# Will this change to a Trainium2 kernel pass its check?

The kernel runs 3 model parts in a row (dcn, ernie, nllbd) on the 8 cores of one Trainium2 chip. It is written with Tile and Bass and kept as a source tree under src/, which a build step joins into one file. The check builds it, runs it in the instruction-level simulator with the race detector on, and compares the outputs with a reference. The source before the change passes.

## The change

~~~diff
--- a/src/common/exchange.py
+++ b/src/common/exchange.py
@@ -41,16 +41,8 @@
         self._full(plan, len(distances) * each, [landing], late)
     def gather_half(self, *pieces, late=3000):
         each = self._each(4 * len(pieces))
-        slots = [self.free.pop(0) for p in range(4)]
-        for arm in self.tc.SwitchCoreId(POOL, n=NODE):
-            rank = arm.logical % 8
-            moves = [(2 * p + rank % 2, dst(rank // 2), src, each) for p in range(4) for dst, src in pieces]
-            routes = [Route(arm, to) for to, *_ in moves]
-            engines = share([r.mask & self.engines for r in routes], [m[3] for m in moves])
-            self.c.remote_dma_fused([r.transfer(m[1], m[2], e, slots[rank // 2]) for r, m, e in zip(routes, moves, engines)], local_sem=self.sent)
-        for p in range(4):
-            self.c.wait_inc(slots[p], len(pieces) * each, acquire=[dst(p) for dst, _ in pieces], expected_ns=late)
-        self.reads += 4 * len(pieces) * each
+        plan = lambda rank: [(2 * p + rank % 2, dst(rank // 2), src, each) for p in range(4) for dst, src in pieces]
+        self._full(plan, 4 * len(pieces) * each, [dst(p) for p in range(4) for dst, _ in pieces], late)
     def finish(self):
         self.c.wait_inc(self.sent, self.reads, block_collective=True)
     def scatter(self, plan, count, landing, late=3500):
--- a/src/common/stream.py
+++ b/src/common/stream.py
@@ -2,7 +2,7 @@
 from concourse import mybir
 from src.common.spmd import span
 SLOT = 4 * 1024
-PIECE, FAST, CALM, SLOW, SEMS = 2048, 12, 5, 3, 17
+PIECE, FAST, CALM, SLOW, SEMS = 2048, 9, 5, 3, 13
 def pieces(dst, src):
     rows, width = dst.shape[1], 2 * math.prod(dst.shape[2:])
     n = max(1, PIECE // width)
--- a/src/dcn/cross.py
+++ b/src/dcn/cross.py
@@ -12,13 +12,14 @@
         x = k[f"dcn.x{i}{'op'[peer]}"]
         project(k, self.acc, range(c.KT), [(w, 0, x, c.KT)], first=not peer, last=bool(peer))
         k.stream.release(f"dcn.c{i}.{peer}")
-    def finish(self):
+    def finish(self, seen=lambda *_: None):
         k, i, acc, nc = self.k, self.i, self.acc, self.k.nc
         first, xo = k["dcn.x0o"], k[f"dcn.x{i}o"]
         out, tmp = k.new(f"dcn.x{i + 1}o"), k.new("dcn.tmp")
         for m in range(c.KT):
             bias = k.dcn_vec.col(f"c{i}", m)
             nc.vector.scalar_tensor_tensor(tmp[:, m, :], acc(m), bias, first[:, m, :], op0=ALU.add, op1=ALU.mult)
+            seen(xo[:, m, :], tmp[:, m, :])
         nc.vector.tensor_tensor(out[:], tmp[:], xo[:], op=ALU.add)
         if i < 2:
             k.exchange.swap([(k[f"dcn.x{i + 1}p"][:], out[:])])
--- a/src/dcn/load.py
+++ b/src/dcn/load.py
@@ -14,11 +14,14 @@
     v = {n: k.ins[f"dcn_b_{n}"] for n in ("c0", "c1", "c2", "d2", "d3", "n")}
     v |= {"g": k.ins["dcn_g_n"], "d1": k.ins["dcn_b_d1"]}
     k.dcn_vec = Vectors(k, "dcn.vec", [(n, [a], a.shape[0] // 128) for n, a in v.items()], engine)
-def turn(k, h):
+def turn(k, h, banks):
     tiles, out = [k[f"dcn.n{i}"] for i in range(3)], k.new(("dcn.x0o", "dcn.x0p")[h])
-    pt = k.arena.bank(4 + h, (128, c.KT, c.ROWS), BF16, name="turn")
-    for kt in range(c.KT):
-        for t, (n, at, *_) in zip(tiles, c.row_tiles(0)):
-            k.nc.tensor.transpose(pt[:, kt, at : at + n], t[:, h, kt :: c.KT], k.ident[:n, :n])
-    (k.nc.scalar.copy if h else k.nc.vector.tensor_copy)(out[:], pt[:])
+    n = c.KT // 2
+    pts = [k.arena.bank(b, (128, n, c.ROWS), BF16, name="turn") for b in banks]
+    for t, (rows, at, *_) in zip(tiles, c.row_tiles(0)):
+        for kt in range(c.KT):
+            to = pts[kt // n][:, kt % n, at : at + rows]
+            k.nc.tensor.transpose(to, t[:, h, kt :: c.KT], k.ident[:rows, :rows])
+    for i, copy in enumerate((k.nc.vector.tensor_copy, k.nc.scalar.copy)):
+        copy(out[:, n * i : n * (i + 1)], pts[i][:])
 
--- a/src/dcn/norm.py
+++ b/src/dcn/norm.py
@@ -4,15 +4,21 @@
 ALU = mybir.AluOpType
 ACT = mybir.ActivationFunctionType
 HALVES = (slice(0, c.KT // 2), slice(c.KT // 2, c.KT))
-def center(k, bank):
-    nc, x = k.nc, k["dcn.x3o"]
-    own, send, cen, sq = (k.new("dcn." + n) for n in ("stat.o", "stat.s", "cen", "sq"))
-    ps = norms.column_sums(k, bank, [x[:]], c.ROWS)
-    nc.scalar.activation(own[:, 0, :], ps[:], ACT.Identity, scale=-1.0 / c.HALF)
-    for blocks in HALVES:
-        nc.vector.tensor_tensor(cen[:, blocks], x[:, blocks], norms.over(own[:, 0, :], c.KT // 2), op=ALU.add)
-        nc.scalar.activation(sq[:, blocks], cen[:, blocks], ACT.Square)
-    nc.scalar.activation(send[:, 0, :], ps[:], ACT.Identity, scale=1.0 / c.HALF)
+class Mean:
+    def __init__(self, k, bank):
+        self.k, self.n, self.sum = k, 0, k.arena.bank(bank, (128, c.ROWS), name="stat")
+    def add(self, *terms):
+        for x in terms:
+            self.n += 1
+            self.k.nc.tensor.matmul(self.sum[:], lhsT=self.k.ones[:], rhs=x, start=self.n == 1, stop=self.n == 2 * c.KT)
+    def center(self):
+        k, nc, x = self.k, self.k.nc, self.k["dcn.x3o"]
+        own, send, cen, sq = (k.new("dcn." + n) for n in ("stat.o", "stat.s", "cen", "sq"))
+        nc.scalar.activation(own[:, 0, :], self.sum[:], ACT.Identity, scale=-1.0 / c.HALF)
+        for blocks in HALVES:
+            nc.vector.tensor_tensor(cen[:, blocks], x[:, blocks], norms.over(own[:, 0, :], c.KT // 2), op=ALU.add)
+            nc.scalar.activation(sq[:, blocks], cen[:, blocks], ACT.Square)
+        nc.scalar.activation(send[:, 0, :], self.sum[:], ACT.Identity, scale=1.0 / c.HALF)
 def variance(k, bank):
     ps = norms.column_sums(k, bank, [k["dcn.sq"][:]], c.ROWS)
     own, send = k["dcn.stat.o"], k["dcn.stat.s"]
@@ -22,9 +28,11 @@
 def finish(k):
     nc, cen = k.nc, k["dcn.cen"]
     both, r, t = k.new("dcn.small"), k.new("dcn.r"), k.new("dcn.t")
-    nc.vector.tensor_tensor(both[:, 0:2, :], k["dcn.stat.o"][:], k["dcn.stat.p"][:], op=ALU.add)
+    own, peer = k["dcn.stat.o"], k["dcn.stat.p"]
     d, var, sq = (both[:, i, :] for i in range(3))
-    nc.vector.scalar_tensor_tensor(sq, d, 0.5, d, op0=ALU.mult, op1=ALU.mult)
+    nc.vector.tensor_tensor(d, own[:, 0, :], peer[:, 0, :], op=ALU.add)
+    nc.scalar.activation(sq, d, ACT.Square, scale=0.5**0.5)
+    nc.vector.tensor_tensor(var, own[:, 1, :], peer[:, 1, :], op=ALU.add)
     nc.vector.tensor_tensor(var, var, sq, op=ALU.add)
     norms.rstd(k, sq, var, c.EPS, scale=0.5, out=r[:])
     nc.vector.scalar_tensor_tensor(t[:], norms.over(d, c.KT), -0.5, cen[:], op0=ALU.mult, op1=ALU.add)
--- a/src/ernie/qkv.py
+++ b/src/ernie/qkv.py
@@ -10,6 +10,12 @@
     _scaled(k, 0, k["dcn.yo"][:, :, 64:])
     k.kv_acc = Accumulators(k, [KV], c.TOK, 2)
     _kv(k, 0)
+    k.square_sum = k.arena.bank(STAT, (128, c.TOK), name="stat")
+    _add(k, 0)
+def _add(k, half):
+    for i in range(half * c.KT, (half + 1) * c.KT):
+        x = k["ernie.sq"][:, i, :]
+        k.nc.tensor.matmul(k.square_sum[:], lhsT=k.ones[:], rhs=x, start=i == 0, stop=i == 2 * c.KT - 1)
 def _scaled(k, half, x):
     gx, sq = (k[n][:, half * c.KT : (half + 1) * c.KT, :] for n in ("ernie.gx", "ernie.sq"))
     norms.gain_and_square(k, x, gx, sq, k.ernie_vec.gains("g_a", half * c.KT), busy=half == 1)
@@ -29,12 +35,12 @@
     own, copies, tmp = k.new("ernie.k"), k.new("ernie.qs"), k.new("ernie.rope")
     raw = k.kv_acc.tiles[0][:, 0:1, :]
     nc.scalar.copy(copies[:, 1, 0:1], raw)
-    ps = norms.column_sums(k, STAT, [k["ernie.sq"][:]], c.TOK)
+    _add(k, 1)
     rot = turned(k, copies[:, 1, 0:1], ROT[1])
-    norms.rstd(k, r[:], ps[:], c.EPS, scale=1.0 / (2 * c.HALF), more=[(rs[:], k.root[:])])
+    norms.rstd(k, r[:], k.square_sum[:], c.EPS, scale=1.0 / (2 * c.HALF), more=[(rs[:], k.root[:])])
     ahead = _query(k, 0)
+    nc.vector.tensor_tensor(tab[:], k["ernie.tab"][:], norms.over(rs[:], 2), op=ALU.mult)
     v = values(k, r)
-    nc.vector.tensor_tensor(tab[:], k["ernie.tab"][:], norms.over(rs[:], 2), op=ALU.mult)
     rope(k, own[:], raw, rot, tmp[:, 1, :, 0:1])
     k.stream.release("ernie.kv")
     keys, all_v = k["ernie.keys"], k["ernie.v"]
--- a/src/ernie/tables.py
+++ b/src/ernie/tables.py
@@ -23,7 +23,6 @@
     k.ernie_vec = Vectors(k, "ernie.vec", items, engine)
 def build(k, bank):
     nc = k.nc
-    k.ernie_vec.cast(bank)
     dup, n, tab = k.new("ernie.tab.d"), k["ernie.tab.n"], k.new("ernie.tab")
     pairs = n[:].rearrange("p a (f o) -> p (a f) o", o=1).broadcast_to([c.TILE, 4 * c.DIM // 2, 2])
     nc.vector.tensor_copy(dup[:].rearrange("p a (f o) -> p (a f) o", o=2), pairs)
--- a/src/schedule.py
+++ b/src/schedule.py
@@ -49,17 +49,17 @@
         for name in landing:
             k.new(name)
         shared = [k[n][:] for n in landing] + [k.y0[:, :], k.y1[:, :]]
+        load.vectors(k, nc.scalar)
         me, other = Core(nc.sync), Core(nc.scalar)
         x = load.tiles(k)
         load.fetch(k, x, 0, me, nc.sync)
         load.fetch(k, x, 1, other, nc.scalar)
-        load.vectors(k, nc.scalar)
         k.pipes = Pipes(tc)
         k.stream = Stream(tc, k.arena.sbuf_pool, k.arena.where["ring"], RING, nc.sync)
         dcn = dcn_plan.loads(ins, me)
         k.stream.follow(dcn)
         consts.build(k)
-        k.exchange = stack.enter_context(Exchange(tc, sems=29, shared=shared))
+        k.exchange = stack.enter_context(Exchange(tc, sems=26, shared=shared))
         norms.load_tables(k)
         stages(k, me, other)
 def stages(k, me, other):
@@ -67,6 +67,8 @@
         first_layer(k, me, other)
         early, late = ernie_config.EARLY, ernie_config.LATE
         qkv.own(k)
+        ernie_tables.build(k, 6)
+        warm.spin(k, 7, 20)
         qkv.peer(k)
         dcn_out.send(k, [4, 6, 7])
         k.nllbd_vec.cast(5)
@@ -99,10 +101,10 @@
             next(work, None)
 def first_layer(k, me, other):
     nc = k.nc
-    warm.spin(k, 7, 24)
-    load.turn(k, 0)
-    load.turn(k, 1)
-    both(cross.Layer(k, 0, [0, 1]), lambda: k.dcn_vec.cast(6))
+    warm.spin(k, 7, 28)
+    k.dcn_vec.cast(6)
+    load.turn(k, 0, [2, 3])
+    both(cross.Layer(k, 0, [0, 1]), lambda: load.turn(k, 1, [4, 5]))
     d1 = deep.First(k, [2, 3, 4, 5])
     d1.part(0)
     d1.part(1)
@@ -119,12 +121,12 @@
     k.stream.follow(ernie[3:] + nllbd[2:])
     c2 = cross.Layer(k, 2, [0, 1])
     c2.part(0)
-    ernie_tables.build(k, 6)
     c2.part(1)
-    c2.finish()
+    mean = norm.Mean(k, 2)
+    c2.finish(mean.add)
     second, h2 = deep.Own(k, "d2", k["dcn.h1o"], [4, 5], 2), k.new("dcn.h2o")
     second.product(0)
-    norm.center(k, 2)
+    mean.center()
     second.product(1)
     for bank in range(2):
         second.close(bank)
@@ -135,6 +137,7 @@
     third = deep.Own(k, "d3", h2, [0, 1, 2, 3], 1, "d3", "n")
     for m in range(dcn_config.KT):
         third.product(m)
+    k.ernie_vec.cast(6)
     for m in range(dcn_config.KT):
         third.close(m)
     norm.output(k, third.acc)
~~~

## Review

The diff drops the cast of ernie_vec from ernie_tables.build, moves build to after qkv.own and casts ernie_vec on bank 6 after the third product loop. This look reads src/schedule.py from line 36 to line 115: what stands before and after each moved statement there, and on which banks?

~~~text
$ cat -n src/schedule.py | sed -n '36,115p'
36	    fixed = [(n, s, d, STAGES[0], STAGES[-1]) for n, s, d in consts.BUFFERS]
37	    return ring + fixed + dcn_plan.BUFFERS + ernie_plan.BUFFERS + nllbd_plan.BUFFERS
38	def shards():
39	    return dcn_config.shards() | ernie_config.shards() | nllbd_config.shards()
40	def run(tc, ins, outs):
41	    nc = tc.nc
42	    k = Kernel(tc, ins, outs)
43	    with ExitStack() as stack:
44	        k.arena = Arena(tc, STAGES, buffers(), BESIDE)
45	        k.arena.open(stack)
46	        k.y0 = nc.dram_tensor("y0_rank0", [1024, 1024], BF16)
47	        k.y1 = nc.dram_tensor("y1_rank0", [768, 1024], BF16)
48	        landing = dcn_plan.SHARED + ernie_plan.SHARED + nllbd_plan.SHARED
49	        for name in landing:
50	            k.new(name)
51	        shared = [k[n][:] for n in landing] + [k.y0[:, :], k.y1[:, :]]
52	        me, other = Core(nc.sync), Core(nc.scalar)
53	        x = load.tiles(k)
54	        load.fetch(k, x, 0, me, nc.sync)
55	        load.fetch(k, x, 1, other, nc.scalar)
56	        load.vectors(k, nc.scalar)
57	        k.pipes = Pipes(tc)
58	        k.stream = Stream(tc, k.arena.sbuf_pool, k.arena.where["ring"], RING, nc.sync)
59	        dcn = dcn_plan.loads(ins, me)
60	        k.stream.follow(dcn)
61	        consts.build(k)
62	        k.exchange = stack.enter_context(Exchange(tc, sems=29, shared=shared))
63	        norms.load_tables(k)
64	        stages(k, me, other)
65	def stages(k, me, other):
66	    with k.tc.manual_schedule(engines={ET.PE, ET.Activation, ET.DVE, ET.Pool, ET.SP}):
67	        first_layer(k, me, other)
68	        early, late = ernie_config.EARLY, ernie_config.LATE
69	        qkv.own(k)
70	        qkv.peer(k)
71	        dcn_out.send(k, [4, 6, 7])
72	        k.nllbd_vec.cast(5)
73	        nllbd_tables.mask(k)
74	        steps(k.memory, 1)
75	        work = other_work(k, late)
76	        fill = lambda gap: [work[step]() for step in FILL.get(gap, ())]
77	        front(k, early, fill)
78	        layer.run(k, [4, 5, 6, 7], fill, lambda: stored_early(k), lambda: stored_late(k, fill))
79	        k.exchange.finish()
80	FILL = {
81	    "mo": ["attend"] * 2,
82	    "x1": ["attend"] * 2,
83	    "up": ["attend"],
84	    "pp": ["attend"] * 2,
85	    "over": ["attend"] * 2 + ["own"],
86	    "softmax 0": ["peer"],
87	    "m0": ["send x1"],
88	    "y0": ["norm"],
89	    "norm c": ["up 0", "up 1"],
90	    "m1": ["join 0 1", "up 2", "up 3"],
91	    "y1": ["join 2 3", "up 4"],
92	    "norm m": ["up 5"],
93	    "hid": ["join 4 5", "down 0", "down 1"],
94	    "end": ["send pp", "add"],
95	}
96	def steps(work, n=None):
97	    for _ in work if n is None else range(n):
98	        if n is not None:
99	            next(work, None)
100	def first_layer(k, me, other):
101	    nc = k.nc
102	    warm.spin(k, 7, 24)
103	    load.turn(k, 0)
104	    load.turn(k, 1)
105	    both(cross.Layer(k, 0, [0, 1]), lambda: k.dcn_vec.cast(6))
106	    d1 = deep.First(k, [2, 3, 4, 5])
107	    d1.part(0)
108	    d1.part(1)
109	    d1.finish()
110	    ernie_tables.fetch(k, other, nc.scalar)
111	    both(cross.Layer(k, 1, [0, 1]))
112	    deep.share(k, "d2", k["dcn.h1o"], [6, 7])
113	    nllbd_tables.vectors(k, nc.scalar)
114	    nllbd_tables.fetch(k, nc.scalar)
115	    ernie, nllbd = ernie_plan.loads(k.ins, me), nllbd_plan.loads(k.ins, me)
~~~

The diff also moves ernie_tables.build out of first_layer into stages and puts the ernie_vec cast in first_layer, after the third product loop. This look reads src/schedule.py from line 100 to line 170: in which order do the layers, their banks and the casts stand before the third product loop and after norm.output?

~~~text
$ cat -n src/schedule.py | sed -n '100,170p'
100	def first_layer(k, me, other):
101	    nc = k.nc
102	    warm.spin(k, 7, 24)
103	    load.turn(k, 0)
104	    load.turn(k, 1)
105	    both(cross.Layer(k, 0, [0, 1]), lambda: k.dcn_vec.cast(6))
106	    d1 = deep.First(k, [2, 3, 4, 5])
107	    d1.part(0)
108	    d1.part(1)
109	    d1.finish()
110	    ernie_tables.fetch(k, other, nc.scalar)
111	    both(cross.Layer(k, 1, [0, 1]))
112	    deep.share(k, "d2", k["dcn.h1o"], [6, 7])
113	    nllbd_tables.vectors(k, nc.scalar)
114	    nllbd_tables.fetch(k, nc.scalar)
115	    ernie, nllbd = ernie_plan.loads(k.ins, me), nllbd_plan.loads(k.ins, me)
116	    k.stream.depth = CALM
117	    k.stream.follow(nllbd[:2] + ernie[:3])
118	    k.stream.depth = SLOW
119	    k.stream.follow(ernie[3:] + nllbd[2:])
120	    c2 = cross.Layer(k, 2, [0, 1])
121	    c2.part(0)
122	    ernie_tables.build(k, 6)
123	    c2.part(1)
124	    c2.finish()
125	    second, h2 = deep.Own(k, "d2", k["dcn.h1o"], [4, 5], 2), k.new("dcn.h2o")
126	    second.product(0)
127	    norm.center(k, 2)
128	    second.product(1)
129	    for bank in range(2):
130	        second.close(bank)
131	        second.relu(bank, h2, "d2")
132	    norm.variance(k, 3)
133	    deep.share(k, "d3", h2, [6, 7])
134	    norm.finish(k)
135	    third = deep.Own(k, "d3", h2, [0, 1, 2, 3], 1, "d3", "n")
136	    for m in range(dcn_config.KT):
137	        third.product(m)
138	    for m in range(dcn_config.KT):
139	        third.close(m)
140	    norm.output(k, third.acc)
141	    k.memory = memory.run(k, [6, 7], [2, 3])
142	    steps(k.memory, 4)
143	def both(layer, between=lambda: None):
144	    layer.part(0)
145	    between()
146	    layer.part(1)
147	    layer.finish()
148	def other_work(k, part):
149	    out = oproj.Output(k, part, [0, 1])
150	    up, down = mlp.Up(k, part, [(2, 3), (0, 1)]), mlp.Down(k, part, [[0, 1, 2, 3]] * 2)
151	    def norm():
152	        norms.load_tables(k)
153	        oproj.peer(k, part, 2)
154	    def half(i):
155	        down.product(i)
156	        down.keep(i)
157	    def send():
158	        down.exchange()
159	        k.stream.release(*("ernie." + n for n in ("o", "gate", "up", "down")))
160	    def add():
161	        down.add()
162	        ernie_out.turn(k, part, [0, 1, 2, 3])
163	        k.done2 = ernie_out.send(k, part)
164	    work = {"attend": lambda: steps(k.attention, 1), "own": lambda: out.product(0), "peer": lambda: out.product(1)}
165	    work |= {"send x1": out.send, "norm": norm, "send pp": send, "add": add}
166	    work |= {f"up {g}": lambda g=g: up.product(g) for g in up.groups}
167	    work |= {f"join {g} {g + 1}": lambda g=g: up.join(g, g + 1) for g in up.groups[::2]}
168	    return work | {f"down {i}": lambda i=i: half(i) for i in range(2)}
169	def store(k, i, done, gathered, rows):
170	    body = lambda: k.nc.sync.dma_start(out=k.outs[i][rows, :], in_=gathered[rows, :])
~~~

The lines show ernie_tables.build(k, 6) at 122 in the old order, casts on bank 6, memory.run with [6, 7], and warm.spin on bank 7. The new build stands after qkv.own. This look reads src/ernie/qkv.py from the diff: which banks do own and peer hold, what is STAT, and where are ernie_vec gains and ernie.tab read?

~~~text
$ cat -n src/ernie/qkv.py | sed -n '1,75p'
1	from concourse import mybir
2	from src.common import norms
3	from src.common.matmul import Accumulators, blocked, project
4	from src.ernie import config as c
5	F32, BF16 = mybir.dt.float32, mybir.dt.bfloat16
6	ALU = mybir.AluOpType
7	KV, STAT, Q, ROT = 4, 5, (6, 7, 0, 1), (2, 3)
8	def own(k):
9	    k.new("ernie.gx"), k.new("ernie.sq")
10	    _scaled(k, 0, k["dcn.yo"][:, :, 64:])
11	    k.kv_acc = Accumulators(k, [KV], c.TOK, 2)
12	    _kv(k, 0)
13	def _scaled(k, half, x):
14	    gx, sq = (k[n][:, half * c.KT : (half + 1) * c.KT, :] for n in ("ernie.gx", "ernie.sq"))
15	    norms.gain_and_square(k, x, gx, sq, k.ernie_vec.gains("g_a", half * c.KT), busy=half == 1)
16	def _kv(k, half):
17	    w = k.stream.get("ernie.kv")[:, half].rearrange("p m k c -> p k m c")
18	    project(k, k.kv_acc, range(2), [(w, 0, k["ernie.gx"][:, half * c.KT :], c.KT)], first=half == 0, last=half == 1)
19	def _query(k, g):
20	    acc = Accumulators(k, [Q[g]], c.TOK, 2)
21	    w = [blocked(t[:]) for t in k.stream.both("ernie.q")]
22	    project(k, acc, range(2), [(w[h], 0, k["ernie.gx"][:, h * c.KT :], c.KT) for h in range(2)], column=2 * g)
23	    return acc.tiles[0][:]
24	def peer(k):
25	    nc = k.nc
26	    _scaled(k, 1, k["dcn.yp"][:])
27	    _kv(k, 1)
28	    r, rs, tab = k.new("ernie.r"), k.new("ernie.rs"), k.new("ernie.tabr")
29	    own, copies, tmp = k.new("ernie.k"), k.new("ernie.qs"), k.new("ernie.rope")
30	    raw = k.kv_acc.tiles[0][:, 0:1, :]
31	    nc.scalar.copy(copies[:, 1, 0:1], raw)
32	    ps = norms.column_sums(k, STAT, [k["ernie.sq"][:]], c.TOK)
33	    rot = turned(k, copies[:, 1, 0:1], ROT[1])
34	    norms.rstd(k, r[:], ps[:], c.EPS, scale=1.0 / (2 * c.HALF), more=[(rs[:], k.root[:])])
35	    ahead = _query(k, 0)
36	    v = values(k, r)
37	    nc.vector.tensor_tensor(tab[:], k["ernie.tab"][:], norms.over(rs[:], 2), op=ALU.mult)
38	    rope(k, own[:], raw, rot, tmp[:, 1, :, 0:1])
39	    k.stream.release("ernie.kv")
40	    keys, all_v = k["ernie.keys"], k["ernie.v"]
41	    k.exchange.gather_half(
42	        (lambda pair: keys[:, pair], own[:, 0]), (lambda pair: all_v[pair * c.KEYS : (pair + 1) * c.KEYS], v[:])
43	    )
44	    q = k.new("ernie.q")
45	    for g in range(4):
46	        raw, copy = ahead, copies[:, g % 2]
47	        nc.scalar.copy(copy, raw)
48	        ahead = _query(k, g + 1) if g < 3 else None
49	        rot = turned(k, copy, ROT[g % 2])
50	        out = q[:, :, 2 * g : 2 * g + 2, :].rearrange("p s h n -> p h s n")
51	        rope(k, out, raw, rot, tmp[:, g % 2])
52	    k.stream.release("ernie.q.0", "ernie.q.1")
53	def values(k, r):
54	    raw, v = k.new("ernie.vr"), k.new("ernie.vo")
55	    k.nc.vector.tensor_tensor(raw[:], k.kv_acc(1), r[:], op=ALU.mult)
56	    pt = k.arena.bank(STAT, (c.KEYS, c.KEY_TILES, c.DIM), BF16, name="turn")
57	    for t in range(c.KEY_TILES):
58	        k.nc.tensor.transpose(pt[:, t, :], raw[:, t * c.KEYS : (t + 1) * c.KEYS], k.ident[:])
59	    k.nc.scalar.copy(v[:], pt[:])
60	    return v
61	def turned(k, copy, bank):
62	    n = copy.shape[1]
63	    rot = k.arena.bank(bank, (128, n, c.TOK), F32, name="rot")
64	    for i in range(n):
65	        k.nc.tensor.matmul(rot[:, i, :], lhsT=k["ernie.turn"][:], rhs=copy[:, i, :], start=i == 0, stop=i == n - 1)
66	    return rot[:]
67	def rope(k, out, raw, rot, tmp):
68	    nc, tab, n = k.nc, k["ernie.tabr"], raw.shape[1]
69	    cos, sin = (norms.over(tab[:, i, :], n) for i in range(2))
70	    a, b = tmp[:, 0], tmp[:, 1]
71	    nc.vector.tensor_tensor(a, raw, cos, op=ALU.mult)
72	    nc.vector.tensor_tensor(b, rot, sin, op=ALU.mult)
73	    if len(out.shape) == 4:
74	        a, b = (x.rearrange("p h (s n) -> p h s n", n=c.ROWS) for x in (a, b))
75	    nc.vector.tensor_tensor(out, a, b, op=ALU.add)
~~~

The diff removes the cast from build in src/ernie/tables.py, and the schedule moves build behind qkv.own. This look reads that file: which tiles does build read and create, and on which engine and bank?

~~~text
$ cat -n src/ernie/tables.py | sed -n '1,60p'
1	import numpy as np
2	from concourse import mybir
3	from src.common.spmd import span
4	from src.common.stream import fetch as fetch_group
5	from src.common.vectors import Vectors
6	from src.ernie import config as c
7	BF16 = mybir.dt.bfloat16
8	ALU = mybir.AluOpType
9	def fetch(k, core, engine):
10	    n, tq = k.new("ernie.tab.n"), k.new("ernie.tq")
11	    moves = [
12	        (n[:, 2 * i + t, :], c.rows_of(k.ins[name], t * c.TILE, c.TILE, span(core.pair, 1)))
13	        for i, name in enumerate(("ernie_cos", "ernie_sin"))
14	        for t in range(2)
15	    ]
16	    rows = np.arange(c.HEADS * c.ROWS) % c.ROWS * c.STRIDE
17	    places = rows[None, :, None] + c.ROWS * c.STRIDE * np.arange(2) + np.arange(4)[:, None, None]
18	    table = k.nc.inline_tensor(places.astype(np.float32))
19	    moves.append((tq[:], table[span(core.pair, 1)].rearrange("o n e -> (o n) e")))
20	    fetch_group(k.tc, engine, k.tc.alloc_semaphore("ernie_tables"), moves, [n, tq])
21	    own, other = core.halves(c.HALF)
22	    items = [(n, [k.ins["ernie_" + n][span(at, c.HALF)] for at in (own, other)], c.KT) for n in ("g_a", "g_m")]
23	    k.ernie_vec = Vectors(k, "ernie.vec", items, engine)
24	def build(k, bank):
25	    nc = k.nc
26	    k.ernie_vec.cast(bank)
27	    dup, n, tab = k.new("ernie.tab.d"), k["ernie.tab.n"], k.new("ernie.tab")
28	    pairs = n[:].rearrange("p a (f o) -> p (a f) o", o=1).broadcast_to([c.TILE, 4 * c.DIM // 2, 2])
29	    nc.vector.tensor_copy(dup[:].rearrange("p a (f o) -> p (a f) o", o=2), pairs)
30	    pt = k.arena.bank(bank, (128, 4, c.TILE), BF16, name="turn")
31	    for i in range(4):
32	        nc.tensor.transpose(pt[:, i, :], dup[:, i, :], k.ident[: c.TILE, : c.TILE])
33	    nc.scalar.copy(tab[:].rearrange("p a (t n) -> p (a t) n", t=2), pt[:])
34	    rotation(k)
35	    tk, mask, tq = k.new("ernie.tk"), k.new("ernie.mask"), k["ernie.tq"]
36	    nc.gpsimd.iota(tk[:], pattern=[[1, 4], [c.STRIDE, c.KEYS]], base=0, channel_multiplier=0, allow_small_or_imprecise_dtypes=True)
37	    for e in range(2):
38	        nc.vector.tensor_scalar(mask[:, e], tk[:], tq[:, e : e + 1], c.NEG, op0=ALU.is_gt, op1=ALU.mult)
39	def rotation(k):
40	    nc, r = k.nc, k.new("ernie.turn")
41	    view = r[:].rearrange("p (f o) -> p f o", o=2)
42	    nc.gpsimd.memset(r[:], 0.0)
43	    for at, fill, base in ((0, -1.0, -1), (1, 1.0, 0)):
44	        nc.gpsimd.affine_select(
45	            out=view[:, :, at], in_=view[:, :, at], pattern=[[-2, 64]], compare_op=ALU.not_equal, fill=fill, base=base, channel_multiplier=1
46	        )
~~~

The diff moves load.vectors ahead of the fetches and moves the casts of dcn_vec and ernie_vec. This look follows the Vectors class imported by the changed load.py and tables.py: which tile, bank and engine does a cast use, and what does col or gains read?

~~~text
$ cat -n src/common/vectors.py | sed -n '1,60p'
1	from concourse import mybir
2	from src.common.stream import fetch
3	class Vectors:
4	    def __init__(self, k, name, items, engine):
5	        self.k, self.at, self.groups, moves = k, {}, [], []
6	        self.raw, self.tile = k.new(name + ".raw"), k.new(name + ".cols")
7	        self.short = k.new(name + ".short") if name + ".short" in k.arena.specs else None
8	        for key, views, m in items:
9	            if not self.groups or self.groups[-1][0] != m:
10	                self.groups.append([m, 0])
11	            g = len(self.groups) - 1
12	            self.at[key] = g, self.groups[g][1]
13	            for v in views:
14	                row = self.groups[g][1]
15	                moves.append((self.rows(g)[row : row + 1], v.rearrange("(o n) -> o n", o=1)))
16	                self.groups[g][1] += 1
17	        self.first = [0]
18	        for m, rows in self.groups:
19	            self.first.append(self.first[-1] + m * even(rows))
20	        fetch(k.tc, engine, k.tc.alloc_semaphore(name.replace(".", "_")), moves, [self.raw])
21	    def rows(self, g):
22	        at = 128 * sum(m for m, _ in self.groups[:g])
23	        return self.raw[:, at : at + 128 * self.groups[g][0]]
24	    def cast(self, bank):
25	        nc, n = self.k.nc, self.first[-1]
26	        pt = self.k.arena.bank(bank, (128, n), mybir.dt.bfloat16, name="turn")
27	        for g, (m, rows) in enumerate(self.groups):
28	            for b in range(m):
29	                at = self.first[g] + b * even(rows)
30	                nc.tensor.transpose(pt[:, at : at + rows], self.rows(g)[:rows, b::m], self.k.ident[:rows, :rows])
31	        for g, (m, rows) in enumerate(self.groups):
32	            blocks = slice(self.first[g], self.first[g + 1])
33	            tiles = [t[:, blocks].rearrange("p (m r) -> p m r", m=m)[:, :, :rows] for t in (pt, self.tile, self.short) if t]
34	            for out in tiles[1:]:
35	                nc.vector.tensor_copy(out, tiles[0])
36	    def place(self, key, index):
37	        g, row = self.at[key]
38	        view, b = divmod(index, self.groups[g][0])
39	        return self.first[g] + b * even(self.groups[g][1]) + row + view
40	    def col(self, key, index=0):
41	        i = self.place(key, index)
42	        return self.tile[:, i : i + 1]
43	    def gains(self, key, first):
44	        at, step = self.place(key, first), even(self.groups[self.at[key][0]][1])
45	        tile = lambda n: self.tile if n == 1 else self.short
46	        return lambda i, n: tile(n)[:, at + step * i : at + step * (i + n - 1) + 1 : step]
47	    def seed(self, accs, *keys):
48	        nc, ident = self.k.nc, self.k.ident
49	        for m in range(accs.blocks):
50	            for i, key in enumerate(keys):
51	                g, row = self.at[key]
52	                step, n = self.groups[g]
53	                pick = ident[:n, row : row + 1].broadcast_to([n, accs.used])
54	                start = i == 0 and accs.opens_bank(m)
55	                nc.tensor.matmul(accs(m), lhsT=self.rows(g)[:n, m::step], rhs=pick, start=start, stop=False)
56	def even(n):
57	    return n + n % 2
~~~

The diff replaces the private slots in gather_half by _full and drops the sems of Exchange from 29 to 26. This look reads src/common/exchange.py: how does _full take semaphores, how many does each caller consume, and who waits on them?

~~~text
$ cat -n src/common/exchange.py | sed -n '1,80p'
1	from concourse import mybir
2	from src.common.routes import ENGINES, NODE, Route, engines_in, share
3	CHIP = [list(range(8))]
4	POOL = [mybir.EngineType.Pool]
5	WIDE = 0xFFFF
6	class Exchange:
7	    def __init__(self, tc, sems, shared):
8	        self.tc, self.engines = tc, WIDE
9	        self.guard = tc.collective(replica_groups=CHIP, sems=sems, shared_outs=shared)
10	    def __enter__(self):
11	        self.c = self.guard.__enter__()
12	        self.sent, *self.free = self.c.sems
13	        self.reads = 0
14	        return self
15	    def __exit__(self, *args):
16	        return self.guard.__exit__(*args)
17	    def _send(self, slot, plan, done=None):
18	        for arm in self.tc.SwitchCoreId(POOL, n=NODE):
19	            moves = plan(arm.logical % 8)
20	            if not moves:
21	                continue
22	            routes = [Route(arm, to) for to, *_ in moves]
23	            scale = 2 if any(len(engines_in(r.mask)) < ENGINES for r in routes) and len({m[0] for m in moves}) == 1 else 1
24	            engines = share([r.mask & self.engines for r in routes], [m[3] // scale for m in moves])
25	            transfers = [r.transfer(m[1], m[2], e, slot) for r, m, e in zip(routes, moves, engines)]
26	            self.c.remote_dma_fused(transfers, local_sem=done)
27	    def _full(self, plan, used, landing, late):
28	        slot = self.free.pop(0)
29	        self._send(slot, plan, self.sent)
30	        self.c.wait_inc(slot, used, acquire=landing, expected_ns=late)
31	        self.reads += used
32	    def _each(self, n):
33	        return len(engines_in(self.engines)) // n
34	    def swap(self, pairs, late=3000):
35	        each = self._each(len(pairs))
36	        plan = lambda rank: [(rank ^ 1, dst, src, each) for dst, src in pairs]
37	        self._full(plan, each * len(pairs), [d for d, _ in pairs], late)
38	    def die(self, landing, source, distances, late=3000):
39	        each, first = self._each(len(distances)), distances[0]
40	        plan = lambda rank: [(rank ^ q, landing[:, q - first], source(rank, q), each) for q in distances]
41	        self._full(plan, len(distances) * each, [landing], late)
42	    def gather_half(self, *pieces, late=3000):
43	        each = self._each(4 * len(pieces))
44	        slots = [self.free.pop(0) for p in range(4)]
45	        for arm in self.tc.SwitchCoreId(POOL, n=NODE):
46	            rank = arm.logical % 8
47	            moves = [(2 * p + rank % 2, dst(rank // 2), src, each) for p in range(4) for dst, src in pieces]
48	            routes = [Route(arm, to) for to, *_ in moves]
49	            engines = share([r.mask & self.engines for r in routes], [m[3] for m in moves])
50	            self.c.remote_dma_fused([r.transfer(m[1], m[2], e, slots[rank // 2]) for r, m, e in zip(routes, moves, engines)], local_sem=self.sent)
51	        for p in range(4):
52	            self.c.wait_inc(slots[p], len(pieces) * each, acquire=[dst(p) for dst, _ in pieces], expected_ns=late)
53	        self.reads += 4 * len(pieces) * each
54	    def finish(self):
55	        self.c.wait_inc(self.sent, self.reads, block_collective=True)
56	    def scatter(self, plan, count, landing, late=3500):
57	        slot = self.free.pop(0)
58	        self._send(slot, plan)
59	        self.c.wait_inc(slot, count, acquire=landing, expected_ns=late)
60	    def to_rank0(self, pieces):
61	        slot, total = self.free.pop(0), 0
62	        for rank in range(8):
63	            total += sum(s for *_, s in pieces(rank)) // (1 if rank < 4 else 2)
64	        self._send(slot, lambda rank: [(0, dst, src, s) for dst, src, s in pieces(rank)])
65	        return slot, total
66	    def on_rank0(self, waits, engine_types, body):
67	        for arm in self.tc.SwitchCoreId(POOL + engine_types, n=NODE):
68	            if arm.logical % 8 == 0:
69	                for slot, total, buf in waits:
70	                    self.c.wait_inc(slot, total, acquire=[buf])
71	                body()
72	    def gather_all(self, dst, src, late=3500):
73	        self._broadcast(dst, src, late, repeat="R p f -> S p R f")
74	    def turn_all(self, dst, src, late=3500):
75	        self._broadcast(dst, src, late, rearrange="R p S f -> S p R f")
76	    def _broadcast(self, dst, src, late, **pattern):
77	        slot = self.free.pop(0)
78	        inc = self.c.remote_dma_broadcast_einops(dst, src, remote_sem=slot, local_sem=self.sent, **pattern)
79	        self.c.wait_inc(slot, inc, acquire=[dst], expected_ns=late)
80	        self.reads += self.tc.nc.gpsimd.remote_dma_broadcast_local_sem_inc
~~~

Build no longer casts, gains reads tiles that cast fills, and _full takes one slot where gather_half took four. Hazards are lifetimes of ernie.vec.raw, ernie.tab.n, ernie.tab.d and dcn.tmp, bank 6 and 7, the stream counts, and the slots. Which stages do the plans give these buffers?

~~~text
$ grep -rnE '"(ernie\.|dcn\.)?(tab|tab\.n|tab\.d|tk|tq|turn|mask|gx|sq|vec\.raw|vec\.cols|vec\.short|tmp|yo|yp|x[0-3][op]|stat\.[osp]|cen|small|n[0-2]|kv|keys)"|^BESIDE|^STAGES|BUFFERS =' src
src/ernie/tables.py:10:    n, tq = k.new("ernie.tab.n"), k.new("ernie.tq")
src/ernie/tables.py:27:    dup, n, tab = k.new("ernie.tab.d"), k["ernie.tab.n"], k.new("ernie.tab")
src/ernie/tables.py:30:    pt = k.arena.bank(bank, (128, 4, c.TILE), BF16, name="turn")
src/ernie/tables.py:35:    tk, mask, tq = k.new("ernie.tk"), k.new("ernie.mask"), k["ernie.tq"]
src/ernie/tables.py:40:    nc, r = k.nc, k.new("ernie.turn")
src/ernie/plan.py:8:BUFFERS = [
src/ernie/plan.py:9:    ("ernie.vec.raw", (4, 512), BF16, "dcn.load", "dcn.d3"),
src/ernie/plan.py:10:    ("ernie.vec.cols", (128, 16), F32, "dcn.load", "late.mlp"),
src/ernie/plan.py:11:    ("ernie.vec.short", (128, 16), BF16, "dcn.load", "late.mlp"),
src/ernie/plan.py:12:    ("ernie.tab.n", (c.TILE, 4, c.DIM // 2), BF16, "dcn.load", "dcn.d3"),
src/ernie/plan.py:13:    ("ernie.tab.d", (c.TILE, 4, c.DIM), BF16, "dcn.load", "dcn.d3"),
src/ernie/plan.py:14:    ("ernie.tab", (128, 2, c.TOK), BF16, "dcn.load", QKV),
src/ernie/plan.py:16:    ("ernie.turn", (128, 128), BF16, "dcn.load", QKV),
src/ernie/plan.py:17:    ("ernie.tq", (128, 2), F32, "dcn.load", "dcn.d3"),
src/ernie/plan.py:18:    ("ernie.tk", (128, 4, c.KEYS), F32, "dcn.load", "dcn.d3"),
src/ernie/plan.py:19:    ("ernie.mask", (128, 2, 4, c.KEYS), BF16, "dcn.load", ATTN),
src/ernie/plan.py:20:    ("ernie.sq", BOTH, BF16, QKV, QKV),
src/ernie/plan.py:23:    ("ernie.gx", BOTH, BF16, QKV, QKV),
src/ernie/plan.py:29:    ("ernie.keys", (128, 4, c.TOK), BF16, "dcn.load", ATTN),
src/ernie/plan.py:34:SHARED = ["ernie.keys", "ernie.v"]
src/ernie/plan.py:45:        ("x1o", block, BF16, rest, rest),
src/ernie/plan.py:46:        ("gx", (128, 2 * c.KT, 2, n), BF16, rest, rest),
src/ernie/plan.py:47:        ("sq", (128, 2 * c.KT, 2, n), BF16, rest, rest),
src/ernie/plan.py:52:        ("yo", block, BF16, rest, rest),
src/ernie/plan.py:55:    landing = [("mp", (128, c.HEADS, n), BF16), ("x1p", (128, 3, c.KT, n), BF16), ("pp", (128, 4, c.KT, n), BF16)]
src/ernie/plan.py:59:SHARED += [f"{p.name}.{s}" for p in (c.EARLY, c.LATE) for s in ("mp", "x1p", "pp")]
src/ernie/plan.py:66:    out = [Load("ernie.kv", (2, 2, c.KT, c.DIM), kv), *halves("ernie.q", core, w["q"], c.HALF)]
src/ernie/attention.py:15:        keys = k["ernie.keys"][:].rearrange("p j (t n) -> p t j n", n=c.KEYS)
src/ernie/attention.py:26:                nc.tensor.matmul(ps[:, n - 1], lhsT=k.ident[:], rhs=k["ernie.mask"][:, s % 2], start=False, stop=True)
src/ernie/attention.py:35:        pt = k.arena.bank(turned[turn % len(turned)], (128, c.KEY_TILES, 128), BF16, name="turn")
src/ernie/qkv.py:9:    k.new("ernie.gx"), k.new("ernie.sq")
src/ernie/qkv.py:10:    _scaled(k, 0, k["dcn.yo"][:, :, 64:])
src/ernie/qkv.py:14:    gx, sq = (k[n][:, half * c.KT : (half + 1) * c.KT, :] for n in ("ernie.gx", "ernie.sq"))
src/ernie/qkv.py:17:    w = k.stream.get("ernie.kv")[:, half].rearrange("p m k c -> p k m c")
src/ernie/qkv.py:18:    project(k, k.kv_acc, range(2), [(w, 0, k["ernie.gx"][:, half * c.KT :], c.KT)], first=half == 0, last=half == 1)
src/ernie/qkv.py:22:    project(k, acc, range(2), [(w[h], 0, k["ernie.gx"][:, h * c.KT :], c.KT) for h in range(2)], column=2 * g)
src/ernie/qkv.py:26:    _scaled(k, 1, k["dcn.yp"][:])
src/ernie/qkv.py:32:    ps = norms.column_sums(k, STAT, [k["ernie.sq"][:]], c.TOK)
src/ernie/qkv.py:37:    nc.vector.tensor_tensor(tab[:], k["ernie.tab"][:], norms.over(rs[:], 2), op=ALU.mult)
src/ernie/qkv.py:39:    k.stream.release("ernie.kv")
(95 lines in all)
~~~

In src/schedule.py the arena is opened with STAGES, buffers() and BESIDE, read only from line 36 on. This look reads the lines above: what are the stages, the ring placement and BESIDE, which decide where ernie.vec.raw and the table tiles lie?

~~~text
$ cat -n src/schedule.py | sed -n '1,37p'
1	from contextlib import ExitStack
2	from concourse import mybir
3	from src.common import consts, norms, warm
4	from src.common.arena import Arena
5	from src.common.exchange import Exchange
6	from src.common.kernel import Kernel
7	from src.common.pipeline import Pipes
8	from src.common.spmd import Core
9	from src.common.stream import CALM, SLOT, SLOW, Stream
10	from src.dcn import config as dcn_config
11	from src.dcn import cross, deep, load, norm
12	from src.dcn import out as dcn_out
13	from src.dcn import plan as dcn_plan
14	from src.ernie import attention, mlp, oproj, qkv
15	from src.ernie import config as ernie_config
16	from src.ernie import out as ernie_out
17	from src.ernie import plan as ernie_plan
18	from src.ernie import tables as ernie_tables
19	from src.nllbd import config as nllbd_config
20	from src.nllbd import inputs, layer, memory
21	from src.nllbd import plan as nllbd_plan
22	from src.nllbd import tables as nllbd_tables
23	BF16 = mybir.dt.bfloat16
24	ET = mybir.EngineType
25	STAGES = [
26	    *("dcn.load", "dcn.c0", "dcn.d1", "dcn.c1", "dcn.d2", "dcn.d3", "ernie.qkv"),
27	    *("early.attn", "early.mlp", "nllbd.mem", "nllbd.run", "late.attn", "late.mlp"),
28	]
29	BESIDE = {
30	    "late.attn": {"early.attn", "early.mlp", "nllbd.mem", "nllbd.run"},
31	    "late.mlp": {"early.mlp", "nllbd.mem", "nllbd.run"},
32	}
33	RING = 27
34	def buffers():
35	    ring = [("ring", (128, RING * SLOT // 2), BF16, STAGES[0], STAGES[-1])]
36	    fixed = [(n, s, d, STAGES[0], STAGES[-1]) for n, s, d in consts.BUFFERS]
37	    return ring + fixed + dcn_plan.BUFFERS + ernie_plan.BUFFERS + nllbd_plan.BUFFERS
~~~

ernie/plan.py lines 9, 12, 13, 17 and 18 end ernie.vec.raw, ernie.tab.n, ernie.tab.d, ernie.tq and ernie.tk at dcn.d3, while ernie.gx and ernie.sq begin at the stage QKV. src/common/arena.py, imported by schedule.py line 4, places them: how are offsets chosen?

~~~text
$ cat -n src/common/arena.py | sed -n '1,80p'
1	from concourse import bass, mybir
2	LIMIT = 207 * 1024
3	BANKS = 8
4	BANK_BYTES = 2048
5	def _size(shape, dtype):
6	    n = mybir.dt.size(dtype)
7	    for d in shape[1:]:
8	        n *= d
9	    return -(-n // 64) * 64
10	class Arena:
11	    def __init__(self, tc, stages, buffers, beside):
12	        self.tc, self.where, self.specs, self.when = tc, {}, {}, {}
13	        place = {name: i for i, name in enumerate(stages)}
14	        for name, shape, dtype, first, last in buffers:
15	            assert name not in self.specs, name
16	            self.specs[name] = (shape, dtype)
17	            used = set(stages[place[first] : place[last] + 1])
18	            self.when[name] = used, used.union(*(beside.get(s, ()) for s in used))
19	        self._place()
20	    def _meet(self, a, b):
21	        (a, near_a), (b, near_b) = self.when[a], self.when[b]
22	        return bool(a & near_b or b & near_a)
23	    def _place(self):
24	        size = {n: _size(*spec) for n, spec in self.specs.items()}
25	        for name in sorted(size, key=lambda n: (-size[n], n)):
26	            at = 0
27	            for lo, hi in sorted((self.where[o], self.where[o] + size[o]) for o in self.where if self._meet(o, name)):
28	                if at + size[name] <= lo:
29	                    break
30	                at = max(at, hi)
31	            self.where[name] = at
32	        self.top = max(self.where[n] + size[n] for n in size)
33	        assert self.top <= LIMIT, f"SBUF plan needs {self.top} bytes per partition: {sorted((-s, n) for n, s in size.items())[:50]}"
34	    def open(self, stack):
35	        self.sbuf_pool = stack.enter_context(self.tc.tile_pool(name="arena", bufs=1))
36	        self.psum_pool = stack.enter_context(self.tc.tile_pool(name="banks", bufs=1, space=bass.MemoryType.PSUM))
37	    def sb(self, name):
38	        shape, dtype = self.specs[name]
39	        return self.sbuf_pool.tile(list(shape), dtype, name=name.replace(".", "_"), offset=self.where[name])
40	    def bank(self, index, shape, dtype=mybir.dt.float32, name="acc"):
41	        assert _size(shape, dtype) <= BANK_BYTES and index < BANKS, (index, shape)
42	        return self.psum_pool.tile(list(shape), dtype, name=name, offset=index * BANK_BYTES)
~~~

The grep showed the stages of the tables in src/ernie/plan.py but stopped before the lines of src/dcn. This look reads lines 1 to 62 of that plan: which tiles of stage QKV could be placed on the bytes of ernie.tab.n, ernie.tab.d, ernie.tq or ernie.tk, and what sizes do they have?

~~~text
$ cat -n src/ernie/plan.py | sed -n '1,62p'
1	from concourse import mybir
2	from src.common.stream import Load, halves, packed
3	from src.common.spmd import span
4	from src.ernie import config as c
5	F32, BF16 = mybir.dt.float32, mybir.dt.bfloat16
6	BOTH = (128, 2 * c.KT, c.TOK)
7	QKV, ATTN = "ernie.qkv", "late.attn"
8	BUFFERS = [
9	    ("ernie.vec.raw", (4, 512), BF16, "dcn.load", "dcn.d3"),
10	    ("ernie.vec.cols", (128, 16), F32, "dcn.load", "late.mlp"),
11	    ("ernie.vec.short", (128, 16), BF16, "dcn.load", "late.mlp"),
12	    ("ernie.tab.n", (c.TILE, 4, c.DIM // 2), BF16, "dcn.load", "dcn.d3"),
13	    ("ernie.tab.d", (c.TILE, 4, c.DIM), BF16, "dcn.load", "dcn.d3"),
14	    ("ernie.tab", (128, 2, c.TOK), BF16, "dcn.load", QKV),
15	    ("ernie.tabr", (128, 2, c.TOK), F32, QKV, QKV),
16	    ("ernie.turn", (128, 128), BF16, "dcn.load", QKV),
17	    ("ernie.tq", (128, 2), F32, "dcn.load", "dcn.d3"),
18	    ("ernie.tk", (128, 4, c.KEYS), F32, "dcn.load", "dcn.d3"),
19	    ("ernie.mask", (128, 2, 4, c.KEYS), BF16, "dcn.load", ATTN),
20	    ("ernie.sq", BOTH, BF16, QKV, QKV),
21	    ("ernie.r", (128, c.TOK), F32, QKV, QKV),
22	    ("ernie.rs", (128, c.TOK), F32, QKV, QKV),
23	    ("ernie.gx", BOTH, BF16, QKV, QKV),
24	    ("ernie.k", (128, 1, c.TOK), BF16, QKV, "late.mlp"),
25	    ("ernie.vr", (128, c.TOK), BF16, QKV, QKV),
26	    ("ernie.vo", (c.KEYS, c.KEY_TILES, c.DIM), BF16, QKV, "late.mlp"),
27	    ("ernie.qs", (128, 2, 2, c.TOK), BF16, QKV, QKV),
28	    ("ernie.rope", (128, 2, 2, 2, c.TOK), BF16, QKV, QKV),
29	    ("ernie.keys", (128, 4, c.TOK), BF16, "dcn.load", ATTN),
30	    ("ernie.v", (128, c.KEY_TILES, c.DIM), BF16, "dcn.load", ATTN),
31	    ("ernie.q", (128, c.UNITS, c.HEADS, c.ROWS), BF16, QKV, ATTN),
32	    ("ernie.tops", (128, c.UNITS, 2), F32, QKV, ATTN),
33	]
34	SHARED = ["ernie.keys", "ernie.v"]
35	def part_buffers(part):
36	    n, tiles, name = part.n, part.units[0] // 2 + 1, part.name
37	    block = (128, c.KT, n)
38	    attn, rest = name + ".attn", name + ".mlp"
39	    own = [
40	        ("p", (128, 3, tiles, 128), BF16, attn, attn),
41	        ("pt", (128, 2, tiles, 128), BF16, attn, attn),
42	        ("work", (128, 128), F32, attn, attn),
43	        ("mo", (128, c.HEADS, n), BF16, attn, rest),
44	        ("x1", block, F32, rest, rest),
45	        ("x1o", block, BF16, rest, rest),
46	        ("gx", (128, 2 * c.KT, 2, n), BF16, rest, rest),
47	        ("sq", (128, 2 * c.KT, 2, n), BF16, rest, rest),
48	        ("r", (128, 2 * n), F32, rest, rest),
49	        ("act", (128, 2, 2, part.group, 2 * n), BF16, rest, rest),
50	        ("hid", (128, c.MT, 2 * n), BF16, rest, rest),
51	        ("part", (128, 2, 2, c.KT, n), BF16, rest, rest),
52	        ("yo", block, BF16, rest, rest),
53	        *((f"out{i}", (rows, c.HALF), BF16, rest, rest) for i, rows in enumerate(part.tiles)),
54	    ]
55	    landing = [("mp", (128, c.HEADS, n), BF16), ("x1p", (128, 3, c.KT, n), BF16), ("pp", (128, 4, c.KT, n), BF16)]
56	    own += [(s, shape, d, "dcn.load", rest) for s, shape, d in landing]
57	    return [(f"{name}.{s}", *spec) for s, *spec in own]
58	BUFFERS += part_buffers(c.EARLY) + part_buffers(c.LATE)
59	SHARED += [f"{p.name}.{s}" for p in (c.EARLY, c.LATE) for s in ("mp", "x1p", "pp")]
60	def loads(ins, core):
61	    w = {n: ins[f"ernie_w_{n}"] for n in ("q", "k", "v", "o", "gate", "up", "down")}
62	    own_first = list(enumerate(core.halves(c.HALF)))
~~~

arena.py lines 20 to 31 place tiles largest first at the lowest gap among those that meet them in a stage, BESIDE counted, so tiles ending at dcn.d3 may share bytes with ernie.gx and ernie.sq. The sizes and stages of the tiles that meet them decide that. Which are they in src/dcn, and what is the constant KT there?

~~~text
$ grep -rnE '^(from .*)?(KT|TOK|TILE|KEYS|ROWS|HALF|DIM|HEADS|UNITS|MT|KEY_TILES|[A-Z]+(, [A-Z_]+)+) = [^(]*|^ +\*?\(+f?"[a-z0-9.{}]+", ?\(.*"dcn\.[a-z0-9]+"|^ +\*?\(+f?"(dcn|nllbd)[^ ]*", ?\(.*(BF16|F32|QKV|MEM)' src/dcn
src/dcn/config.py:2:ROWS = 256
src/dcn/config.py:6:HALF = 512
src/dcn/config.py:7:KT = HALF // 128
src/dcn/plan.py:7:    ("dcn.n0", (c.LEAD, 2, c.HALF), BF16, "dcn.load", "dcn.load"),
src/dcn/plan.py:8:    ("dcn.n1", (c.NEXT, 2, c.HALF), BF16, "dcn.load", "dcn.load"),
src/dcn/plan.py:9:    ("dcn.n2", (c.NEXT, 2, c.HALF), BF16, "dcn.load", "dcn.load"),
src/dcn/plan.py:10:    ("dcn.vec.raw", (7, 1536), BF16, "dcn.load", "dcn.d3"),
src/dcn/plan.py:11:    ("dcn.vec.cols", (128, 48), F32, "dcn.load", "dcn.d3"),
src/dcn/plan.py:19:    ("dcn.h1o", (128, 2 * c.KT, c.ROWS), BF16, "dcn.d1", "dcn.d2"),
src/dcn/plan.py:26:    ("dcn.stat.o", (128, 2, c.ROWS), F32, "dcn.d2", "ernie.qkv"),
src/dcn/plan.py:27:    ("dcn.stat.s", (128, 2, c.ROWS), F32, "dcn.d2", "ernie.qkv"),
src/dcn/plan.py:28:    ("dcn.stat.p", (128, 2, c.ROWS), F32, "dcn.load", "dcn.d3"),
src/dcn/plan.py:30:    ("dcn.r", (128, c.ROWS), BF16, "dcn.d3", "dcn.d3"),
src/dcn/plan.py:31:    ("dcn.small", (128, 3, c.ROWS), F32, "dcn.d3", "dcn.d3"),
src/dcn/plan.py:33:    ("dcn.yp", (128, c.KT, 2 * c.NEXT), BF16, "dcn.load", "ernie.qkv"),
src/dcn/plan.py:34:    ("dcn.out0", (c.LEAD, c.HALF), BF16, "dcn.d3", "late.mlp"),
src/dcn/plan.py:35:    ("dcn.out1", (c.NEXT, c.HALF), BF16, "dcn.d3", "late.mlp"),
src/dcn/plan.py:36:    ("dcn.out2", (c.NEXT, c.HALF), BF16, "dcn.d3", "late.mlp"),
~~~

This look goes into src/nllbd, whose plan is joined to the buffers in schedule.py line 37 and whose memory.run stands before qkv.own at lines 141 and 142: which nllbd tiles live in the dcn stages or in ernie.qkv, and with what sizes?

~~~text
$ grep -rnE '^(KT|TOK|TILE|KEYS|ROWS|HALF|DIM|HEADS|MT|[A-Z_]+(, [A-Z_]+)*) = [^(]|^ +\*?\(+f?"[a-z0-9_.{}]+", ?\(.*(BF16|F32)' src/nllbd
src/nllbd/proj.py:6:ACT = mybir.ActivationFunctionType
src/nllbd/proj.py:7:ALU = mybir.AluOpType
src/nllbd/config.py:1:POS = 96
src/nllbd/config.py:2:PART = POS // 2
src/nllbd/config.py:3:KT = 8
src/nllbd/config.py:4:DIM = 64
src/nllbd/config.py:5:HEADS = 2
src/nllbd/config.py:6:OWN = HEADS * DIM
src/nllbd/config.py:7:MEM = 384
src/nllbd/config.py:8:MEM_TILES = MEM // 128
src/nllbd/config.py:9:HIDDEN = 512
src/nllbd/config.py:10:SCALE = 0.125
src/nllbd/config.py:11:EPS = 1e-5
src/nllbd/config.py:12:NEG = -(2.0**30)
src/nllbd/inputs.py:4:ALU = mybir.AluOpType
src/nllbd/inputs.py:5:ACT = mybir.ActivationFunctionType
src/nllbd/tables.py:7:ALU = mybir.AluOpType
src/nllbd/mlp.py:4:ACT = mybir.ActivationFunctionType
src/nllbd/mlp.py:5:ALU = mybir.AluOpType
src/nllbd/plan.py:10:ROWS = 8 * len(NORMS) + 4 + 8
src/nllbd/plan.py:11:SMALL = {"memory": ("ck", "cv"), "small": ("q", "k", "v", "o", "cq", "co")}
src/nllbd/plan.py:12:MEM, RUN = "dcn.d3", "nllbd.run"
src/nllbd/plan.py:13:BUFFERS = [
src/nllbd/plan.py:14:    ("nllbd.vec.raw", (6, 1664), BF16, "dcn.load", "ernie.qkv"),
src/nllbd/plan.py:15:    ("nllbd.vec.cols", (128, ROWS), F32, "dcn.load", RUN),
src/nllbd/plan.py:16:    ("nllbd.rows", (1, len(BIAS_ROWS), 128), BF16, "dcn.load", RUN),
src/nllbd/plan.py:17:    ("nllbd.tq", (c.POS, 1), F32, "dcn.load", "ernie.qkv"),
src/nllbd/plan.py:18:    ("nllbd.tk", (c.POS, c.POS), F32, "dcn.load", "ernie.qkv"),
src/nllbd/plan.py:19:    ("nllbd.mask", (c.POS, c.POS), BF16, "dcn.load", RUN),
src/nllbd/plan.py:20:    ("nllbd.mem.t", (128, c.KT, c.MEM), BF16, MEM, "early.attn"),
src/nllbd/plan.py:21:    ("nllbd.ck", (128, c.MEM), BF16, MEM, RUN),
src/nllbd/plan.py:22:    ("nllbd.cv", (128, c.MEM_TILES, c.OWN), BF16, MEM, RUN),
src/nllbd/plan.py:27:    ("nllbd.bn", (c.POS, 2, 6), F32, RUN, RUN),
src/nllbd/plan.py:28:    ("nllbd.mv", (c.POS, 3), F32, RUN, RUN),
src/nllbd/plan.py:30:    ("nllbd.qk", (128, 2, c.POS), BF16, RUN, RUN),
src/nllbd/plan.py:31:    ("nllbd.v", (c.POS, 1, c.OWN), BF16, RUN, RUN),
src/nllbd/plan.py:32:    ("nllbd.p", (c.POS, 2, c.MEM), BF16, RUN, RUN),
src/nllbd/plan.py:33:    ("nllbd.pt", (128, 2, c.MEM_TILES, c.POS), BF16, RUN, RUN),
src/nllbd/plan.py:34:    ("nllbd.tops", (c.POS, 4), F32, RUN, RUN),
src/nllbd/plan.py:35:    ("nllbd.work", (128, c.POS), F32, RUN, RUN),
(48 lines in all)
~~~

The two greps printed dcn ROWS 256 and HALF 512, so KT 4, and part of the tile lists, but not the shared-shape dcn tiles nor ernie TILE and KEYS, so the offsets of ernie.tab.n, tab.d, tq and tk against ernie.gx and ernie.sq remain open, as does the dtype of dcn.tmp. Does the changed kernel pass the check?

## Verdict

1. The change moves casts, load.turn and ernie_tables.build, accumulates the mean and square sums early, merges gather_half's slots, and lowers the semaphore counts.
2. Gains: vectors.py 43-46 reads tiles filled by cast, 24-35. build held that cast (tables.py 26); now it stands in d3, inside the stage of ernie.vec.raw (plan.py 9) and before qkv.own. Closed.
3. Slots: exchange.py 44 took four, 28 takes one, so 29 becomes 26. The single wait needs the whole total 4 * len(pieces) * each and acquires each landing piece. Closed.
4. Banks: qkv.py 7 gives KV 4, STAT 5; build uses 6, spin 7. The old peer already put Q on 6 and 7 between memory's steps (schedule.py 142 and 74). The new cast on bank 6 follows deep.share [6, 7], whose body was not read: likely drained.
5. ernie.tab reaches its reader in peer after build. Closed.
6. The heaviest risk is lifetime. ernie.tab.n, tab.d, tq and tk end at dcn.d3 (plan.py 12, 13, 17, 18), but build now follows creation of gx and sq. Shared bytes would likely block. arena.py 25-31 places the larger gx and sq first; the small tables must fit gaps free through all dcn stages, so likely lie higher. Open.
7. The dtype of dcn.tmp in Mean.add and the stream's 13 semaphores for depth 9 were not opened: open, both likely harmless. On balance it likely passes.

Forecast: passes.

## The check

~~~text
tile_stack_dcn_ernie_nllbd.py: 39 modules, 1662 lines
Relative error of output 0 in the simulator: 4.449e-03
Relative error of output 1 in the simulator: 5.387e-03
Relative error of output 2 in the simulator: 6.326e-03
1 passed
~~~

## What the pass rests on

The run printed 1 passed with relative errors up to 6.326e-03. Among the guards, the cast of ernie_vec before qkv.own supplies the gains that _scaled passes on. Does gain_and_square in src/common/norms.py, and any other place in src, read gains, and where else is ernie_vec used?

~~~text
$ grep -rnE 'ernie_vec|def gain_and_square|gain\(|gains\(|\.cast\(|qkv\.own' src
src/ernie/tables.py:23:    k.ernie_vec = Vectors(k, "ernie.vec", items, engine)
src/ernie/qkv.py:21:    norms.gain_and_square(k, x, gx, sq, k.ernie_vec.gains("g_a", half * c.KT), busy=half == 1)
src/ernie/oproj.py:29:    norms.gain_and_square(k, x, gx, sq, k.ernie_vec.gains("g_m", half * c.KT))
src/schedule.py:69:        qkv.own(k)
src/schedule.py:74:        k.nllbd_vec.cast(5)
src/schedule.py:105:    k.dcn_vec.cast(6)
src/schedule.py:140:    k.ernie_vec.cast(6)
src/common/vectors.py:43:    def gains(self, key, first):
src/common/norms.py:18:def gain_and_square(k, x, gx, sq, gain, busy=False):
src/common/norms.py:22:            k.nc.vector.tensor_scalar(gx[:, i, :], x[:, i, :], gain(i, 1), None, op0=ALU.mult)
src/common/norms.py:24:        wide = gain(0, blocks).rearrange("p (b o) -> p b o", o=1).broadcast_to([n, blocks, width])
~~~

This look follows the same reader into src/common/norms.py: which engines and operations in gain_and_square take the values that gains returns, so that a missing write would show as a read of unwritten bytes?

~~~text
$ grep -rnE 'gain|def |nc\.(vector|scalar|gpsimd)' src/common/norms.py
5:def load_tables(k):
6:    k.nc.scalar.preload_act_table_set(TABLES)
7:def rstd(k, work, var, eps, scale=1.0, out=None, more=()):
8:    k.nc.scalar.activation(work, var, ACT.Ln, bias=k.eps[eps][: work.shape[0], :], scale=scale)
10:        k.nc.scalar.activation(view, work, ACT.Exp, bias=factor, scale=-0.5)
11:    k.nc.scalar.activation(work if out is None else out, work, ACT.Exp, scale=-0.5)
12:def column_sums(k, bank, parts, width):
18:def gain_and_square(k, x, gx, sq, gain, busy=False):
22:            k.nc.vector.tensor_scalar(gx[:, i, :], x[:, i, :], gain(i, 1), None, op0=ALU.mult)
24:        wide = gain(0, blocks).rearrange("p (b o) -> p b o", o=1).broadcast_to([n, blocks, width])
25:        k.nc.vector.tensor_tensor(gx, x, wide, op=ALU.mult)
27:        k.nc.vector.tensor_tensor(sq, x, x, op=ALU.mult)
29:        k.nc.scalar.activation(sq, x, ACT.Square)
30:def over(ap, n):
~~~

The grep over src lists the one ernie_vec.cast at schedule.py 140, before qkv.own at 69 in program order because first_layer runs first, and two gains readers, qkv.py 21 and oproj.py 29; norms.py 22 and 25 read them on vector. What happens when the same cast runs right after own?

The change takes ernie_vec.cast out of build, which now runs after qkv.own, and keeps it ahead of own in first_layer. That position guards gain_and_square, whose vector operations at norms.py 22 or 25 read ernie.vec.cols or ernie.vec.short, filled by the copies in vectors.py 35. The patch moves the same cast to just after own. The gains are then read before anything has written them, and the read check should report uninitialized bytes.

~~~diff
--- a/src/schedule.py
+++ b/src/schedule.py
@@ -67,6 +67,7 @@
         first_layer(k, me, other)
         early, late = ernie_config.EARLY, ernie_config.LATE
         qkv.own(k)
+        k.ernie_vec.cast(6)
         ernie_tables.build(k, 6)
         warm.spin(k, 7, 20)
         qkv.peer(k)
@@ -137,7 +138,6 @@
     third = deep.Own(k, "d3", h2, [0, 1, 2, 3], 1, "d3", "n")
     for m in range(dcn_config.KT):
         third.product(m)
-    k.ernie_vec.cast(6)
     for m in range(dcn_config.KT):
         third.close(m)
     norm.output(k, third.acc)
~~~

Bad read: the build likely succeeds, and the simulator should stop at the vector operation of gain_and_square called from qkv.own, reporting uninitialized bytes of ernie_vec_short or ernie_vec_cols.

~~~text
tile_stack_dcn_ernie_nllbd.py: 39 modules, 1662 lines
E   concourse.bass_interp.WorkerFailure: Worker process crashed during simulation: 3 (exit code 1)
E   Worker 3 raised RuntimeError: Attempt to read data for sbuf tensor ernie_vec_cols_624 (id: 57) accessed memory that's uninitialized [len(self.mem_ids) = 168]
E   caused by RuntimeError: in instruction I-1808: OpDebugInfo(OpDebugInfoData { op_name: None, tensorizer_id: None, filename: Some("tile_stack_dcn_ernie_nllbd.py"), lineno: Some(409), bass_funcname: Some("common_norms__gain_and_square"), kernel_name: Some("test_tile_stack_dcn_ernie_nllbd:timed_kernel"), 
1 failed
~~~

## Why

The change takes the ernie_vec cast out of ernie_tables.build, which now follows qkv.own, and puts it in first_layer, ahead of own. The copies in src/common/vectors.py line 35 fill ernie.vec.cols, and gain_and_square, called from own, reads gains there. The changed kernel passed; with only that cast moved to just after own, worker 3 reported an uninitialized read of ernie_vec_cols in gain_and_square. That isolates the place of the cast. The runs do not isolate the merged gather_half slot, the lower semaphore counts, or the byte placement of the table tiles against ernie.gx and ernie.sq. In these runs the kernel held with the ernie_vec cast ahead of the gain read in qkv.own, and failed with the cast behind that read.

Read before the verdict: src/schedule.py:36-115, src/schedule.py:100-170, src/ernie/qkv.py:1-75, src/ernie/tables.py:1-60, src/common/vectors.py:1-60, src/common/exchange.py:1-80, src/schedule.py:1-37, src/common/arena.py:1-80, src/ernie/plan.py:1-62.
